# Will this change to a Trainium2 kernel pass its check?

The kernel runs 3 model parts in a row (ditxl, bertb, codegen350) on the 8 cores of one Trainium2 chip. It is written with Tile and Bass and kept as a source tree under src/, which a build step joins into one file. The check builds it, runs it in the instruction-level simulator with the race detector on, and compares the outputs with a reference. The source before the change passes.

## The change

~~~diff
--- a/src/common/attn.py
+++ b/src/common/attn.py
@@ -105,22 +105,22 @@
         maximum(k, a, 1, i)
         t_tile(k, a, 0, i)
         exp(k, a, 0, i)
+        if i == 0 and first:
+            first()
+        if i == 2 and second:
+            second()
         if i:
             pv(k, a, 0, i - 1)
-    if first:
-        first()
+    if third:
+        third()
     row(k, a, 1, 0)
     empty_row(k, a, 1, 0, k.dve)
     pv(k, a, 0, n - 1)
     row(k, a, 1, 1)
     empty_row(k, a, 1, 1, k.dve)
-    if second:
-        second()
     for i in range(n):
         t_tile(k, a, 1, i)
         exp(k, a, 1, i)
-        if i == 1 and third:
-            third()
         if i:
             pv(k, a, 1, i - 1)
         else:
--- a/src/ditxl/heads.py
+++ b/src/ditxl/heads.py
@@ -8,7 +8,7 @@
 def run(k):
     a, s, pe = heads(k), k.s, k.pe
     tile = lambda i: (attn.s_tile(k, a, 0, i), attn.maximum(k, a, 0, i))
-    b0, b1 = a.o_banks
+    bank = a.o_banks[1]
     qkv.tokens(k)
     columns.columns(k, 4)
     qkv.turn(k, 0)
@@ -28,5 +28,8 @@
     attn.row(k, a, 0, 0)
     attn.empty_row(k, a, 0, 0, k.act)
     pe.wait_ge(s.qv_act, 2)
-    attn.second_half(k, a, lambda: mod.second_sums(k, b1), lambda: mod.second_rest(k, b1), lambda: (columns.second_biases(k), mod.second_rows(k, b0)))
+    mod.second_sums(k, bank)
+    attn.second_half(
+        k, a, lambda: mod.second_rest(k, bank), lambda: (columns.second_biases(k), mod.second_rows(k, bank)),
+        lambda: pe.wait_ge(s.md_dve, 9))
 
--- a/src/ditxl/mod.py
+++ b/src/ditxl/mod.py
@@ -82,7 +82,6 @@
     rest(k, k.bank(bank), k.t.d_wm2b, c.M2, c.WM2 + 1, k.t.d_m2, 4)
 def second_rows(k, bank):
     t = k.t
-    k.pe.wait_ge(k.s.at_mix, 2)
     rows(k, k.bank(bank), c.M2, t.d_m2, t.d_m2r, 4, 7)
     exchange.gather(k, t.d_m2a[:], t.d_m2r[:], k.s.x_m2, "R b f -> S b R f")
 def second_total(k, bank):
~~~

## Review

Nothing has been printed yet beyond the change itself, which moves three hooks in src/common/attn.py and the bank given to second_rows. This look asks what second_half, pv, row, exp and maximum do and which semaphores they wait on.

~~~text
$ cat -n src/common/attn.py | sed -n '1,80p'
1	from src.common.kernel import ACT, ALU, AX
2	class Heads:
3	    def __init__(self, n, e, aug, scale, slots, o_banks, qT, kT, vA, pT, nmax, rec, mix, base):
4	        self.n, self.e, self.aug, self.scale, self.slots, self.o_banks = n, e, aug, scale, slots, o_banks
5	        self.qT, self.kT, self.vA, self.pT, self.nmax, self.rec, self.mix = qT, kT, vA, pT, nmax, rec, mix
6	        self.b = base
7	def slot(k, a, r):
8	    return k.bank(a.slots[r % 3], 2 if a.n > 4 else 1)
9	def spans(a):
10	    return [(x, min(512, 128 * a.n - x)) for x in range(0, 128 * a.n, 512)]
11	def s_tile(k, a, h, i):
12	    s, pe, n, b = k.s, k.pe, a.n, a.b
13	    if h == 0 and i >= 3:
14	        pe.wait_ge(s.at_max, b["max"] + i - 2)
15	    elif h == 1 and i == 0:
16	        pe.wait_ge(s.at_max, b["max"] + n - 1)
17	    elif h == 1 and i == 1:
18	        pe.wait_ge(s.at_row, b["row"] + 1 + (n > 4))
19	    elif h == 1:
20	        pe.wait_ge(s.at_exp, b["exp"] + i - 1)
21	    r = i if h == 0 else n + 1 + 2 * i
22	    ps = slot(k, a, r)
23	    for x, w in spans(a):
24	        last = pe.matmul(ps[:, x : x + w], a.qT[h][:, 128 * i : 128 * i + 128], a.kT[h][:, x : x + w], start=True, stop=True)
25	    last.then_inc(s.at_pe, 1)
26	def maximum(k, a, h, i):
27	    s, dve, n = k.s, k.dve, a.n
28	    r = i if h == 0 else n + 1 + 2 * i
29	    dve.wait_ge(s.at_pe, a.b["pe"] + seen(a, r))
30	    dve.reduce_max(a.nmax[:, h * n + i : h * n + i + 1], slot(k, a, r)[:, : 128 * n], axis=AX.X, negate=True).then_inc(s.at_max, 1)
31	def parts(a):
32	    return (0, 4, a.n) if a.n > 4 else (0, 0, a.n)
33	def row(k, a, h, p):
34	    s, pe, n, b = k.s, k.pe, a.n, a.b
35	    r = n if h == 0 else 3 * n + 1
36	    first, last = parts(a)[p : p + 2]
37	    if p == 0 and h == 0:
38	        pe.wait_ge(s.at_max, b["max"] + n - 2)
39	    elif p == 0:
40	        pe.wait_ge(s.at_exp, b["exp"] + n - 1)
41	    if first == last:
42	        return
43	    pe.wait_ge(s.at_max, b["max"] + n * h + last)
44	    ps = slot(k, a, r)
45	    for i in range(first, last):
46	        mm = pe.matmul(ps[a.aug : a.aug + 1, 128 * i : 128 * i + 128], a.nmax[:, h * n + i : h * n + i + 1], k.t.ident[:], start=True, stop=True)
47	    mm.then_inc(s.at_pe, 1)
48	def empty_row(k, a, h, p, engine):
49	    n = a.n
50	    r = n if h == 0 else 3 * n + 1
51	    first, last = (128 * x for x in parts(a)[p : p + 2])
52	    if first == last:
53	        return
54	    engine.wait_ge(k.s.at_pe, a.b["pe"] + seen(a, r) - 1 + (p == 1))
55	    out, ps = a.qT[h][a.aug : a.aug + 1, first:last], slot(k, a, r)[a.aug : a.aug + 1, first:last]
56	    done = engine.copy(out, ps) if engine is k.act else engine.tensor_copy(out, ps)
57	    done.then_inc(k.s.at_row, 1)
58	def seen(a, r):
59	    more = a.n > 4
60	    return r + 1 + more * ((r >= a.n) + (r >= 3 * a.n + 1))
61	def t_tile(k, a, h, i):
62	    s, pe, n, b = k.s, k.pe, a.n, a.b
63	    if i == 0:
64	        pe.wait_ge(s.at_row, b["row"] + (h + 1) * (1 + (n > 4)))
65	    if h == 0:
66	        pe.wait_ge(s.at_max, b["max"] + n + i)
67	    elif i == 1:
68	        pe.wait_ge(s.at_exp, b["exp"] + n)
69	    elif i >= 3:
70	        pe.wait_ge(s.at_exp, b["exp"] + n + i - 2)
71	    r = n + 2 + 2 * i if h == 0 else 3 * n + 2 + i
72	    ps = slot(k, a, r)
73	    for x, w in spans(a):
74	        last = pe.matmul(ps[:, x : x + w], a.kT[h][:, 128 * i : 128 * i + 128], a.qT[h][:, x : x + w], start=True, stop=True)
75	    last.then_inc(s.at_pe, 1)
76	def exp(k, a, h, i):
77	    s, act, n = k.s, k.act, a.n
78	    r = n + 2 + 2 * i if h == 0 else 3 * n + 2 + i
79	    act.wait_ge(s.at_pe, a.b["pe"] + seen(a, r))
80	    act.activation(a.pT[:, h, i, :], slot(k, a, r)[:, : 128 * n], ACT.Exp, scale=a.scale).then_inc(s.at_exp, 1)
~~~

The lines printed show slot, the waits of s_tile, row and t_tile on at_max, at_row and at_exp, and the wait of exp on at_pe; pv and second_half come after line 80. This look asks where pv starts, which bank it writes, and what it waits on.

~~~text
$ cat -n src/common/attn.py | sed -n '81,160p'
81	def pv(k, a, h, i):
82	    s, pe, n = k.s, k.pe, a.n
83	    pe.wait_ge(s.at_exp, a.b["exp"] + h * n + i + 1)
84	    w = a.e + 1
85	    o = k.bank(a.o_banks[h])
86	    for j in range(n):
87	        last = pe.matmul(o[:, w * j : w * j + w], a.pT[:, h, i, 128 * j : 128 * j + 128], a.vA[:, i, h, :w], start=i == 0 and j == 0, stop=i == n - 1, skip_group_check=True)
88	    if i == n - 1:
89	        last.then_inc(s.at_pv, 1)
90	def finish(k, a, h):
91	    s, dve, n, w = k.s, k.dve, a.n, a.e + 1
92	    o = k.bank(a.o_banks[h])[:, : n * w].rearrange("p (j w) -> p j w", w=w)
93	    dve.wait_ge(s.at_pv, a.b["pv"] + h + 1)
94	    if h == 1:
95	        dve.wait_ge(s.at_mix, a.b["mix"] + 2)
96	    dve.reciprocal(a.rec[:], o[:, :, a.e : a.e + 1]).then_inc(s.at_mix, 1)
97	    dve.wait_ge(s.at_mix, a.b["mix"] + 2 * h + 1)
98	    dve.tensor_mul(a.mix[:, :, a.e * h : a.e * h + a.e], o[:, :, : a.e], a.rec[:].to_broadcast([128, n, a.e])).then_inc(s.at_mix, 1)
99	def second_half(k, a, first=None, second=None, third=None):
100	    n = a.n
101	    row(k, a, 0, 1)
102	    empty_row(k, a, 0, 1, k.act)
103	    for i in range(n):
104	        s_tile(k, a, 1, i)
105	        maximum(k, a, 1, i)
106	        t_tile(k, a, 0, i)
107	        exp(k, a, 0, i)
108	        if i:
109	            pv(k, a, 0, i - 1)
110	    if first:
111	        first()
112	    row(k, a, 1, 0)
113	    empty_row(k, a, 1, 0, k.dve)
114	    pv(k, a, 0, n - 1)
115	    row(k, a, 1, 1)
116	    empty_row(k, a, 1, 1, k.dve)
117	    if second:
118	        second()
119	    for i in range(n):
120	        t_tile(k, a, 1, i)
121	        exp(k, a, 1, i)
122	        if i == 1 and third:
123	            third()
124	        if i:
125	            pv(k, a, 1, i - 1)
126	        else:
127	            finish(k, a, 0)
128	    pv(k, a, 1, n - 1)
129	    finish(k, a, 1)
~~~

The first eighty lines of src/common/attn.py show the slots in use by three-way rotation and waits per tile. This look asks how second_sums, second_rest and second_rows in src/ditxl/mod.py work and which semaphores they use.

~~~text
$ cat -n src/ditxl/mod.py | sed -n '1,80p'
1	from src.common import exchange
2	from src.common.kernel import ACT, ALU, BF
3	from src.common.setup import IDENT
4	from src.common.stream import RING
5	from src.ditxl import config as c
6	def cond(k, bank):
7	    t, s = k.t, k.s
8	    k.pe.wait_ge(s.su_pool, IDENT)
9	    k.pe.wait_ge(s.rows_m, 32)
10	    ps = k.bank(bank, dt=BF)[:, :2]
11	    k.pe.transpose(ps, t.d_cond[:], t.ident[:2, :2]).then_inc(s.md_pe, 1)
12	    k.dve.wait_ge(s.md_pe, 1)
13	    k.dve.tensor_copy(t.d_cc[:], ps).then_inc(s.md_dve, 1)
14	    k.act.wait_ge(s.md_dve, 1)
15	    k.act.activation(t.d_th[:], t.d_cc[:], ACT.Tanh, scale=0.5).then_inc(s.md_act, 1)
16	    k.dve.wait_ge(s.md_dve, 1)
17	    k.dve.tensor_scalar(t.d_half[:], t.d_cc[:], 0.5, None, ALU.mult).then_inc(s.md_dve, 1)
18	def silu(k):
19	    t, s = k.t, k.s
20	    k.dve.wait_ge(s.md_dve, 2)
21	    k.dve.wait_ge(s.md_act, 1)
22	    k.dve.scalar_tensor_tensor(t.d_silu[:], t.d_th[:], 1.0, t.d_half[:], ALU.add, ALU.mult).then_inc(s.md_dve, 1)
23	def sums(k, ps, w, blocks, load):
24	    t, s, pe = k.t, k.s, k.pe
25	    pe.wait_ge(k.ring[load % RING], 16 * (load // RING + 1))
26	    pe.wait_ge(s.md_dve, 3)
27	    for b in blocks:
28	        pe.matmul(ps[:, b : b + 1], w[:, 128 * b : 128 * b + 128], t.d_silu[:, 0:1], start=b == 0, stop=False, skip_group_check=True)
29	def rest(k, ps, w, n, load, mine, pe_at):
30	    t, s, pe, dve = k.t, k.s, k.pe, k.dve
31	    pe.wait_ge(k.ring[load % RING], 16 * (load // RING + 1))
32	    for b in range(n):
33	        last = pe.matmul(ps[:, b : b + 1], w[:, 128 * b : 128 * b + 128], t.d_silu[:16, 1:2], start=False, stop=True, skip_group_check=True)
34	    last.then_inc(s.md_pe, 1)
35	    dve.wait_ge(s.md_pe, pe_at + 1)
36	    dve.tensor_copy(mine[:], ps[:, :n]).then_inc(s.md_dve, 1)
37	def rows(k, ps, n, mine, out, pe_at, dve_at):
38	    t, s, pe, dve = k.t, k.s, k.pe, k.dve
39	    pe.wait_ge(s.md_dve, dve_at + 1)
40	    pe.wait_ge(s.su_pool, IDENT + 1)
41	    pe.matmul(ps[:n, :128], mine[:], t.ident_f[:], start=True, stop=True).then_inc(s.md_pe, 1)
42	    dve.wait_ge(s.md_pe, pe_at + 2)
43	    dve.tensor_copy(out[:], ps[:n, :128]).then_inc(s.md_dve, 1)
44	    k.pool.wait_ge(s.md_dve, dve_at + 2)
45	def total(k, bank, n, every, sem, dve_at):
46	    t, s, pe = k.t, k.s, k.pe
47	    pe.wait_ge(sem, exchange.RECV)
48	    pe.wait_ge(s.md_dve, dve_at + 2)
49	    for r in range(8):
50	        last = pe.matmul(k.bank(bank)[:, :n], every[:, r, :], t.ident_f[:n, :n], start=r == 0, stop=r == 7)
51	    last.then_inc(s.md_pe, 1)
52	def first(k, bank):
53	    t, ps = k.t, k.bank(bank)
54	    sums(k, ps, t.d_wm1, range(c.M1), c.WM1)
55	    rest(k, ps, t.d_wm1b, c.M1, c.WM1 + 1, t.d_m1, 1)
56	    rows(k, ps, c.M1, t.d_m1, t.d_m1r, 1, 3)
57	    exchange.gather(k, t.d_m1a[:], t.d_m1r[:], k.s.x_m1, "R b f -> S b R f")
58	def first_total(k, bank):
59	    total(k, bank, c.M1, k.t.d_m1a, k.s.x_m1, 3)
60	def first_columns(k, bank):
61	    t, s, dve = k.t, k.s, k.dve
62	    ps = k.bank(bank)
63	    dve.wait_ge(s.md_pe, 4)
64	    dve.wait_ge(s.b1_dve, 1)
65	    dve.tensor_add(t.d_sh1[:], ps[:, 0:9], t.d_b1[:, 0:9]).then_inc(s.md_dve, 1)
66	    dve.tensor_add(t.d_sc1[:], ps[:, 9:18], t.d_b1[:, 9:18]).then_inc(s.md_dve, 1)
67	def apply_first(k):
68	    t, s, dve, act = k.t, k.s, k.dve, k.act
69	    dve.wait_ge(s.md_dve, 7)
70	    dve.wait_ge(s.ln_ev, c.NT)
71	    act.wait_ge(s.md_dve, 7)
72	    act.wait_ge(s.ln_ev, c.NT)
73	    for j in range(c.KC):
74	        sc, sh = t.d_sc1[:, j : j + 1], t.d_sh1[:, j : j + 1]
75	        if j % 3 == 2:
76	            act.activation(t.d_hT[:, j, :], t.d_xT[:, j, :], ACT.Identity, bias=sh, scale=sc).then_inc(s.md_ha, 1)
77	        else:
78	            dve.tensor_scalar(t.d_hT[:, j, :], t.d_xT[:, j, :], sc, sh, ALU.mult, ALU.add).then_inc(s.md_h, 1)
79	def second_sums(k, bank):
80	    sums(k, k.bank(bank), k.t.d_wm2, range(c.M2), c.WM2)
~~~

pv for head 1 writes o_banks[1] and is called at lines 125 and 128, and rows writes md_pe, then md_dve, with a pool wait at dve_at + 2. This look asks what the remaining second-phase functions in src/ditxl/mod.py read and wait on.

~~~text
$ cat -n src/ditxl/mod.py | sed -n '79,130p'
79	def second_sums(k, bank):
80	    sums(k, k.bank(bank), k.t.d_wm2, range(c.M2), c.WM2)
81	def second_rest(k, bank):
82	    rest(k, k.bank(bank), k.t.d_wm2b, c.M2, c.WM2 + 1, k.t.d_m2, 4)
83	def second_rows(k, bank):
84	    t = k.t
85	    k.pe.wait_ge(k.s.at_mix, 2)
86	    rows(k, k.bank(bank), c.M2, t.d_m2, t.d_m2r, 4, 7)
87	    exchange.gather(k, t.d_m2a[:], t.d_m2r[:], k.s.x_m2, "R b f -> S b R f")
88	def second_total(k, bank):
89	    t, s, dve = k.t, k.s, k.dve
90	    total(k, bank, c.M2, t.d_m2a, s.x_m2, 7)
91	    b = t.d_cols
92	    dve.wait_ge(s.md_pe, 7)
93	    dve.wait_ge(s.co_dve, 3)
94	    dve.tensor_add(t.d_mod[:].rearrange("p m f -> p (m f)"), k.bank(bank)[:, : c.M2], t.d_bm[:]).then_inc(s.md_dve, 1)
95	    dve.wait_ge(s.md_dve, 10)
96	    dve.tensor_mul(t.d_mbo[:], t.d_mod[:, 0, :], b[:, c.B_O : c.B_O + 9]).then_inc(s.md_dve, 1)
97	    dve.tensor_mul(t.d_mbd[:], t.d_mod[:, 3, :], b[:, c.B_DOWN : c.B_DOWN + 9]).then_inc(s.md_dve, 1)
~~~

second_sums was seen at lines 79 and 80 of src/ditxl/mod.py. This look asks in what order the run function of src/ditxl/heads.py places all work before and after second_half, and which banks it names.

~~~text
$ cat -n src/ditxl/heads.py | sed -n '1,60p'
1	from src.common import attn
2	from src.ditxl import config as c
3	from src.ditxl import columns, mod, qkv
4	def heads(k):
5	    t = k.t
6	    zero = dict(pe=0, max=0, row=0, exp=0, pv=0, mix=0)
7	    return attn.Heads(c.NT, c.E, c.AUG, c.SCALE, (0, 2, 6), (4, 5), (t.d_qT0, t.d_qT1), (t.d_kT0, t.d_kT1), t.d_vA, t.d_pT, t.d_nmax, t.d_rec, t.d_mix, zero)
8	def run(k):
9	    a, s, pe = heads(k), k.s, k.pe
10	    tile = lambda i: (attn.s_tile(k, a, 0, i), attn.maximum(k, a, 0, i))
11	    b0, b1 = a.o_banks
12	    qkv.tokens(k)
13	    columns.columns(k, 4)
14	    qkv.turn(k, 0)
15	    qkv.empty_turn(k, k.act, 0, 0), qkv.empty_turn(k, k.dve, 1, 0)
16	    qkv.turn(k, 1)
17	    qkv.empty_turn(k, k.act, 0, 1), qkv.empty_turn(k, k.act, 1, 1)
18	    pe.wait_ge(s.qt_dve, 1)
19	    tile(0)
20	    pe.wait_ge(s.qt_act, 2)
21	    tile(1)
22	    pe.wait_ge(s.qt_act, 3)
23	    tile(2)
24	    pe.wait_ge(s.co_dve, 1)
25	    qkv.v(k, 0)
26	    tile(3), tile(4), tile(5)
27	    qkv.v(k, 1)
28	    attn.row(k, a, 0, 0)
29	    attn.empty_row(k, a, 0, 0, k.act)
30	    pe.wait_ge(s.qv_act, 2)
31	    attn.second_half(k, a, lambda: mod.second_sums(k, b1), lambda: mod.second_rest(k, b1), lambda: (columns.second_biases(k), mod.second_rows(k, b0)))
~~~

The hook parameters first, second and third sit in a shared file, so other callers could be altered too. This look asks which lines of src/ call second_half or name o_banks, at_mix, or the count md_dve.

~~~text
$ grep -rnE 'second_half|o_banks|at_mix|md_dve|second_rows|second_rest|second_sums|second_total|second_biases' src
src/ditxl/columns.py:19:def second_biases(k):
src/ditxl/mod.py:13:    k.dve.tensor_copy(t.d_cc[:], ps).then_inc(s.md_dve, 1)
src/ditxl/mod.py:14:    k.act.wait_ge(s.md_dve, 1)
src/ditxl/mod.py:16:    k.dve.wait_ge(s.md_dve, 1)
src/ditxl/mod.py:17:    k.dve.tensor_scalar(t.d_half[:], t.d_cc[:], 0.5, None, ALU.mult).then_inc(s.md_dve, 1)
src/ditxl/mod.py:20:    k.dve.wait_ge(s.md_dve, 2)
src/ditxl/mod.py:22:    k.dve.scalar_tensor_tensor(t.d_silu[:], t.d_th[:], 1.0, t.d_half[:], ALU.add, ALU.mult).then_inc(s.md_dve, 1)
src/ditxl/mod.py:26:    pe.wait_ge(s.md_dve, 3)
src/ditxl/mod.py:36:    dve.tensor_copy(mine[:], ps[:, :n]).then_inc(s.md_dve, 1)
src/ditxl/mod.py:39:    pe.wait_ge(s.md_dve, dve_at + 1)
src/ditxl/mod.py:43:    dve.tensor_copy(out[:], ps[:n, :128]).then_inc(s.md_dve, 1)
src/ditxl/mod.py:44:    k.pool.wait_ge(s.md_dve, dve_at + 2)
src/ditxl/mod.py:48:    pe.wait_ge(s.md_dve, dve_at + 2)
src/ditxl/mod.py:65:    dve.tensor_add(t.d_sh1[:], ps[:, 0:9], t.d_b1[:, 0:9]).then_inc(s.md_dve, 1)
src/ditxl/mod.py:66:    dve.tensor_add(t.d_sc1[:], ps[:, 9:18], t.d_b1[:, 9:18]).then_inc(s.md_dve, 1)
src/ditxl/mod.py:69:    dve.wait_ge(s.md_dve, 7)
src/ditxl/mod.py:71:    act.wait_ge(s.md_dve, 7)
src/ditxl/mod.py:79:def second_sums(k, bank):
src/ditxl/mod.py:81:def second_rest(k, bank):
src/ditxl/mod.py:83:def second_rows(k, bank):
src/ditxl/mod.py:85:    k.pe.wait_ge(k.s.at_mix, 2)
src/ditxl/mod.py:88:def second_total(k, bank):
src/ditxl/mod.py:94:    dve.tensor_add(t.d_mod[:].rearrange("p m f -> p (m f)"), k.bank(bank)[:, : c.M2], t.d_bm[:]).then_inc(s.md_dve, 1)
src/ditxl/mod.py:95:    dve.wait_ge(s.md_dve, 10)
src/ditxl/mod.py:96:    dve.tensor_mul(t.d_mbo[:], t.d_mod[:, 0, :], b[:, c.B_O : c.B_O + 9]).then_inc(s.md_dve, 1)
src/ditxl/mod.py:97:    dve.tensor_mul(t.d_mbd[:], t.d_mod[:, 3, :], b[:, c.B_DOWN : c.B_DOWN + 9]).then_inc(s.md_dve, 1)
src/ditxl/own.py:6:    pe.wait_ge(s.md_dve, 10)
src/ditxl/own.py:13:    dve.wait_ge(s.md_dve, 12)
src/ditxl/heads.py:11:    b0, b1 = a.o_banks
src/ditxl/heads.py:31:    attn.second_half(k, a, lambda: mod.second_sums(k, b1), lambda: mod.second_rest(k, b1), lambda: (columns.second_biases(k), mod.second_rows(k, b0)))
src/ditxl/oproj.py:12:    k.pool.wait_ge(s.at_mix, 4)
src/schedule.py:35:    mod.second_total(k, 4)
src/schedule.py:63:    k.pe.wait_ge(k.s.at_mix, 8)
src/common/attn.py:3:    def __init__(self, n, e, aug, scale, slots, o_banks, qT, kT, vA, pT, nmax, rec, mix, base):
src/common/attn.py:4:        self.n, self.e, self.aug, self.scale, self.slots, self.o_banks = n, e, aug, scale, slots, o_banks
src/common/attn.py:85:    o = k.bank(a.o_banks[h])
src/common/attn.py:92:    o = k.bank(a.o_banks[h])[:, : n * w].rearrange("p (j w) -> p j w", w=w)
src/common/attn.py:95:        dve.wait_ge(s.at_mix, a.b["mix"] + 2)
src/common/attn.py:96:    dve.reciprocal(a.rec[:], o[:, :, a.e : a.e + 1]).then_inc(s.at_mix, 1)
src/common/attn.py:97:    dve.wait_ge(s.at_mix, a.b["mix"] + 2 * h + 1)
(47 lines in all)
~~~

The change drops pe.wait_ge at_mix 2; schedule.py line 35 calls second_total on bank 4, which is o_banks[0] and is read by finish for head 0. This look asks what stands between second_half and line 35, and on which banks.

~~~text
$ cat -n src/schedule.py | sed -n '1,75p'
1	from concourse import mybir
2	from src.bertb import ff, qkv as bqkv
3	from src.bertb import heads as bheads
4	from src.bertb import oproj as boproj
5	from src.bertb import out as bout
6	from src.codegen350 import ff as cff
7	from src.codegen350 import keys, rot, scores
8	from src.codegen350 import qkv as cqkv
9	from src import stream_order as stream
10	from src.codegen350.load import COUNTS
11	from src.plan import FIRST, LOADED, SCORES, SECOND, SUM
12	from src.common import exchange, setup
13	from src.common.warm import warm
14	from src.ditxl import columns, down, heads, ln1, load, mod, oproj, out, own, qkv, up
15	BF, ACT = mybir.dt.bfloat16, mybir.ActivationFunctionType
16	def first_vectors(k):
17	    mod.silu(k)
18	    load.short_rows(k)
19	    columns.first_biases(k, 6)
20	    mod.first(k, 7)
21	    load.late_rows(k)
22	def start(k):
23	    k.act.preload_act_table_set("exp_and_others")
24	    setup.constants(k)
25	    load.early(k)
26	    qkv.fixed(k)
27	    mod.cond(k, 7)
28	    k.act.preload_act_table_set("natural_log_exp_and_others")
29	    ln1.ln1(k, lambda: first_vectors(k), lambda: mod.first_total(k, 7))
30	    mod.first_columns(k, 7)
31	    mod.apply_first(k)
32	def ditxl(k):
33	    heads.run(k)
34	    oproj.send_mix(k)
35	    mod.second_total(k, 4)
36	    own.own_rows(k, 4)
37	    bqkv.columns(k, 4)
38	    warm(k, 6, 4)
39	    oproj.project(k, 0), oproj.ln2_start(k, 0), oproj.ln2_end(k, 0), oproj.send_h2(k, 0)
40	    oproj.project(k, 1)
41	    up.up(k, 0)
42	    oproj.ln2_start(k, 1)
43	    up.up(k, 1)
44	    oproj.ln2_end(k, 1), oproj.send_h2(k, 1)
45	    k.act.preload_act_table(ACT.Gelu_apprx_tanh)
46	    up.up(k, 2)
47	    bqkv.fixed(k)
48	    down.residual(k, 0)
49	    down.down(k, 0, 0, 6)
50	    down.down(k, 0, 6, 9)
51	    down.total(k, 0, 0), bqkv.hand_over(k, 0)
52	    down.total(k, 0, 1), bqkv.hand_over(k, 1)
53	    for m in range(2):
54	        up.late(k, m, m + 1), up.gelu(k, 1, m, m + 1)
55	    k.act.preload_act_table_set("natural_log_exp_and_others")
56	def bertb(k):
57	    bqkv.products(k), bqkv.empty(k)
58	    bheads.run(k, lambda: (down.total(k, 0, 2), boproj.residual(k)))
59	    boproj.send_mix(k, 8)
60	    up.late(k, 2, 3)
61	    k.pe.wait_ge(k.s.up_act, 6)
62	    up.late(k, 3, 1)
63	    k.pe.wait_ge(k.s.at_mix, 8)
64	    keys.turns(k, 0, (0, 4, 5))
65	    keys.turned(k, k.pe, 3)
66	    boproj.project(k)
67	    k.pe.wait_ge(k.s.up_act, 7)
68	    up.late(k, 4, 2, 0, 4)
69	    boproj.ln_start(k)
70	    up.late(k, 4, 2, 4)
71	    boproj.ln_end(k)
72	    warm(k, 0, 6)
73	    rot.ranks(k), rot.masks(k)
74	    k.act.preload_act_table(ACT.Gelu_apprx_tanh)
75	    up.gelu(k, 1, 2, 3), up.gelu(k, 1, 3, 1), up.gelu(k, 1, 4, 2)
~~~

A gather over exchange follows rows in second_rows, with a pool wait ahead of it. This look asks which queue and engine the gather uses and what it waits on.

~~~text
$ cat -n src/common/exchange.py | sed -n '1,70p'
1	from concourse.replica_groups import CoreAddress, get_dma_mask_from_physical, logical_to_physical_core_id
2	RECV = 16
3	SENT = 16
4	TO0 = 4
5	def gather(k, every, mine, sem, pattern, sent=None):
6	    k.pool.remote_dma_broadcast_einops(every, mine, sem, sent or k.s.sent, repeat=pattern)
7	def scatter(k, every, mine, sem, pattern, sent=None):
8	    k.pool.remote_dma_broadcast_einops(every, mine, sem, sent or k.s.sent, rearrange=pattern)
9	def to_rank0(k, dst_of, src, sem, sent, own):
10	    for arm in k.pool.switch_core_id(n=128):
11	        rank = arm.logical % 8
12	        if rank == 0:
13	            k.pool.dma_start(dst_of(0), src).then_inc(own, 16)
14	            continue
15	        here = logical_to_physical_core_id(arm.logical)
16	        there = logical_to_physical_core_id(arm.logical - rank)
17	        mask, engines = get_dma_mask_from_physical(here, there), 0
18	        for bit in range(16):
19	            if mask >> bit & 1 and bin(engines).count("1") < TO0:
20	                engines |= 1 << bit
21	        peer = CoreAddress.from_physical(there)
22	        k.pool.remote_dma(dst_of(rank), src, sem, sent, peer.pnc, peer.rid, engines)
23	def wait_rank0(engine, sems, sends, sent, own):
24	    for arm in engine.switch_core_id(n=128):
25	        if arm.logical % 8:
26	            engine.wait_ge(sent, sends * TO0)
27	            continue
28	        engine.wait_ge(own, 16 * sends)
29	        for sem in sems:
30	            engine.wait_ge(sem, 7 * TO0)
~~~

heads.py calls qkv.v between the score tiles of head 0 and waits on qv_act 2 just before second_half. This look asks which banks qkv.v and qkv.turn use, since bank 5 is now written earlier.

~~~text
$ cat -n src/ditxl/qkv.py | sed -n '1,70p'
1	from src.common.kernel import ACT, ALU
2	from src.common.stream import RING
3	from src.ditxl import config as c
4	TILE_BANK = (6, 7, 0, 1, 2, 3)
5	V_BANK = (4, 5)
6	TURN_BANK = ((6, 0), (2, 6))
7	def fixed(k):
8	    t, s, pool = k.t, k.s, k.pool
9	    todo = [(t.d_vA[:, :, :, c.E : c.E + 1], 1.0)] + [(v[64:128, :], 0.0) for v in (t.d_qT0, t.d_kT0, t.d_qT1, t.d_kT1)]
10	    todo += [(v[c.AUG : c.AUG + 1, :], 1.0) for v in (t.d_kT0, t.d_kT1)]
11	    pool.wait_ge(s.su_pool, 9)
12	    for i, (out, value) in enumerate(todo):
13	        pool.wait_ge(s.su_fix, i)
14	        pool.memset(out, value).then_inc(s.su_fix, 1)
15	FIXED = 7
16	def tokens(k):
17	    t, s, pe = k.t, k.s, k.pe
18	    pe.wait_ge(s.w_q, 16)
19	    pe.wait_ge(k.ring[c.WK % RING], 16 * (c.WK // RING + 1))
20	    for j in range(c.KC):
21	        pe.wait_ge((s.md_h, s.md_h, s.md_ha)[j % 3], (2 * (j // 3) + 1, 2 * (j // 3) + 2, j // 3 + 1)[j % 3])
22	        for n in range(c.NT):
23	            last = pe.matmul(k.bank(TILE_BANK[n])[:, :288], t.d_hT[:, j, 128 * n : 128 * n + 128], t.d_wqkv[:, 0:2, j, :], start=j == 0, stop=j == c.KC - 1)
24	            if j == c.KC - 1:
25	                last.then_inc(s.qk_pe, 1)
26	    for n in range(c.NT):
27	        engine, done = ((k.act, s.qk_act), (k.dve, s.qk_dve))[n % 2]
28	        engine.wait_ge(s.qk_pe, n + 1)
29	        src = k.bank(TILE_BANK[n])[:, :288]
30	        (engine.copy(t.d_qk[:, n, :], src) if engine is k.act else engine.tensor_copy(t.d_qk[:, n, :], src)).then_inc(done, 1)
31	def v(k, u):
32	    t, s, pe, act = k.t, k.s, k.pe, k.act
33	    if u == 0:
34	        pe.wait_ge(s.w_v, 16)
35	    ps = k.bank(V_BANK[u])
36	    for i in range(3):
37	        for j in range(c.KC):
38	            n = 128 * (3 * u + i)
39	            last = pe.matmul(ps[:, 144 * i : 144 * i + 144], t.d_hT[:, j, n : n + 128], t.d_wqkv[:, 2, j, :], start=j == 0, stop=j == c.KC - 1)
40	    last.then_inc(s.qv_pe, 1)
41	    act.wait_ge(s.qv_pe, u + 1)
42	    act.copy(t.d_vA[:, 3 * u : 3 * u + 3, :, : c.E], ps[:, :432].rearrange("p (i h e) -> p i h e", i=3, h=2)).then_inc(s.qv_act, 1)
43	def turn(k, h):
44	    t, s, pe = k.t, k.s, k.pe
45	    pe.wait_ge(s.qk_act, 3)
46	    pe.wait_ge(s.qk_dve, 3)
47	    for i in range(2):
48	        if (h, i) == (1, 1):
49	            pe.wait_ge(s.qt_act, 1)
50	        ps = k.bank(TURN_BANK[h][i], 2)
51	        for n in range(c.NT):
52	            at = 144 * i + c.E * h
53	            last = pe.matmul(ps[: c.E, 128 * n : 128 * n + 128], t.d_qk[:, n, at : at + c.E], t.ident[:], start=True, stop=True)
54	        last.then_inc(s.qt_pe, 1)
55	def empty_turn(k, engine, i, h):
56	    t, s = k.t, k.s
57	    out = ((t.d_qT0, t.d_qT1), (t.d_kT0, t.d_kT1))[i][h][: c.E, :]
58	    at = (c.B_Q, c.B_K)[i] + h
59	    ps, bias = k.bank(TURN_BANK[h][i], 2)[: c.E, : c.T], t.d_cols[: c.E, at : at + 1]
60	    engine.wait_ge(s.co_dve, 1)
61	    engine.wait_ge(s.su_fix, FIXED)
62	    engine.wait_ge(s.qt_pe, 2 * h + i + 1)
63	    if engine is k.act:
64	        engine.activation(out, ps, ACT.Identity, bias=bias).then_inc(s.qt_act, 1)
65	    else:
66	        engine.tensor_scalar(out, ps, bias, None, ALU.add).then_inc(s.qt_dve, 1)
~~~

The ring waits for WM2, now taken by second_sums directly ahead of second_half, and for WM2 + 1, taken by second_rest in the first hook, come earlier. This look asks in src/ditxl/load.py which queue loads them and what those loads wait for.

~~~text
$ cat -n src/ditxl/load.py | sed -n '1,70p'
1	from src.common.stream import RING, issue, issue_by_rank
2	from src.ditxl import config as c
3	def early(k):
4	    t, act, g = k.t, k.act, lambda n: k.ins["ditxl_" + n]
5	    act.wait_ge(k.s.su_pool, 1)
6	    act.dma_start(t.d_cond[0:1, :], g("cond")[:, 0:128]).then_inc(k.s.rows_m, 16)
7	    act.dma_start(t.d_cond[1:2, :16], g("cond")[:, 128:144]).then_inc(k.s.rows_m, 16)
8	    act.dma_start(t.d_rows1[:], g("b_mod")[0 : 2 * c.D].rearrange("(n p) -> n p", p=128)).then_inc(k.s.rows_1, 16)
9	def short_rows(k):
10	    t, g, x = k.t, lambda n: k.ins["ditxl_" + n].rearrange("(k p) n -> p k n", p=128), c.X[3]
11	    k.act.wait_ge(k.ring[x % RING], 16 * (x // RING + 1))
12	    k.act.dma_start(t.d_wqkv[:, 0], g("w_q")).then_inc(k.s.w_q, 16)
13	def late_rows(k):
14	    g = k.ins["ditxl_w_v"].rearrange("(k p) n -> p k n", p=128)
15	    k.pool.wait_ge(k.s.x_m1, 16)
16	    k.pool.dma_start(k.t.d_wqkv[:, 2], g).then_inc(k.s.w_v, 16)
17	def rows(k):
18	    t, sp, g = k.t, k.sp, lambda n: k.ins["ditxl_" + n]
19	    sp.wait_ge(k.s.su_pool, 2)
20	    r = t.d_rows
21	    whole = lambda at, v, n: sp.dma_start(r[at : at + n, :], v.rearrange("(n p) -> n p", p=128)).then_inc(k.s.rows_d, 16)
22	    for i, n in ((c.B_Q, "q"), (c.B_K, "k")):
23	        sp.dma_start(r[i : i + 2, : c.E], g("b_" + n).rearrange("(h e) -> h e", e=c.E)).then_inc(k.s.rows_d, 16)
24	    whole(c.B_MOD, g("b_mod")[2 * c.D :], 36)
25	    whole(c.B_V, g("b_v"), 9)
26	    whole(c.B_O, g("b_o"), 9)
27	    whole(c.B_DOWN, g("b_down"), 9)
28	    whole(c.B_UP, g("b_up")[0:512], 4)
29	    sp.dma_start(r[c.B_UP + 4 : c.B_UP + 5, :64], g("b_up")[512:576].rearrange("(n p) -> n p", p=64)).then_inc(k.s.rows_d, 16)
30	ROW_DMAS = 8
31	def first(k):
32	    t, g = k.t, lambda n: k.ins["ditxl_" + n]
33	    x, wm, one = g("x").rearrange("(p j) d -> p j d", j=c.NT), g("w_mod"), 128 * c.M1
34	    tile = lambda j: (t.d_x[:, j, :], x[:, j, :])
35	    issue(k, c.X[0], [tile(0), tile(1), (t.d_wm1[:], wm[0:128, :one]), (t.d_wm1b[:], wm[128:144, :one]), tile(2), tile(3), tile(4), tile(5)])
36	    k.sp.wait_ge(k.s.x_m1, 16)
37	    issue(k, c.WK, [(t.d_wqkv[:, 1], g("w_k").rearrange("(k p) n -> p k n", p=128))])
38	def second(k):
39	    t, g = k.t, lambda n: k.ins["ditxl_" + n]
40	    kp = lambda w: w.rearrange("(k p) n -> p k n", p=128)
41	    wm, one, wo, wdn = g("w_mod"), 128 * c.M1, kp(g("w_o")), g("w_down")
42	    xr = g("x").rearrange("(h r l) d -> r h l d", h=2, r=8)
43	    issue(k, c.WO, [(t.d_wo[:, :5, :], wo[:, :5, :]), (t.d_wo[:, 5:, :], wo[:, 5:, :])])
44	    issue(k, c.WUP, [(t.d_wup[:], kp(g("w_up"))), (t.d_wdn[:, :4, :], kp(wdn[0:512, :])), (t.d_wdn[:64, 4, :], wdn[512:576, :])])
45	    k.sp.wait_ge(k.s.md_h, 6)
46	    k.sp.wait_ge(k.s.md_ha, 3)
47	    issue(k, c.WM2, [(t.d_wm2[:], wm[0:128, one:]), (t.d_wm2b[:], wm[128:144, one:])])
48	    issue_by_rank(k, c.XO, 2, lambda r: [(t.d_xo[c.L * h : c.L * (h + 1), :], xr[r, h]) for h in range(2)])
~~~

load.py lines 45 and 46 tie WM2 to md_h and md_ha, and load.py uses issue for the ring semaphores. This look asks how src/common/stream.py orders loads and whether a load of WM2 can wait on an attention result.

~~~text
$ grep -rnE . src/common/stream.py
1:RING = 8
2:NAMES = [f"stream{i}" for i in range(RING)]
3:def issue(k, first, loads):
4:    for i, (dst, src) in enumerate(loads, first):
5:        if i >= RING:
6:            k.sp.wait_ge(k.ring[i % RING], 16 * (i // RING))
7:        k.sp.dma_start(dst, src).then_inc(k.ring[i % RING], 16)
8:def issue_by_rank(k, first, count, loads_of):
9:    for i in range(first, first + count):
10:        if i >= RING:
11:            k.sp.wait_ge(k.ring[i % RING], 16 * (i // RING))
12:    for arm in k.sp.switch_core_id(n=128):
13:        for i, (dst, src) in enumerate(loads_of(arm.logical % 8), first):
14:            k.sp.dma_start(dst, src).then_inc(k.ring[i % RING], 16)
~~~

The wait dropped from PE is at_mix 2. This look asks for every wait or increment on at_pv and at_mix, to see whether PE or Pool meets finish for head 0 elsewhere before second_total.

~~~text
$ grep -rnE 'at_mix|at_pv|x_m2|x_m1' src
src/ditxl/mod.py:57:    exchange.gather(k, t.d_m1a[:], t.d_m1r[:], k.s.x_m1, "R b f -> S b R f")
src/ditxl/mod.py:59:    total(k, bank, c.M1, k.t.d_m1a, k.s.x_m1, 3)
src/ditxl/mod.py:85:    k.pe.wait_ge(k.s.at_mix, 2)
src/ditxl/mod.py:87:    exchange.gather(k, t.d_m2a[:], t.d_m2r[:], k.s.x_m2, "R b f -> S b R f")
src/ditxl/mod.py:90:    total(k, bank, c.M2, t.d_m2a, s.x_m2, 7)
src/ditxl/load.py:15:    k.pool.wait_ge(k.s.x_m1, 16)
src/ditxl/load.py:36:    k.sp.wait_ge(k.s.x_m1, 16)
src/ditxl/oproj.py:12:    k.pool.wait_ge(s.at_mix, 4)
src/schedule.py:63:    k.pe.wait_ge(k.s.at_mix, 8)
src/common/attn.py:89:        last.then_inc(s.at_pv, 1)
src/common/attn.py:93:    dve.wait_ge(s.at_pv, a.b["pv"] + h + 1)
src/common/attn.py:95:        dve.wait_ge(s.at_mix, a.b["mix"] + 2)
src/common/attn.py:96:    dve.reciprocal(a.rec[:], o[:, :, a.e : a.e + 1]).then_inc(s.at_mix, 1)
src/common/attn.py:97:    dve.wait_ge(s.at_mix, a.b["mix"] + 2 * h + 1)
src/common/attn.py:98:    dve.tensor_mul(a.mix[:, :, a.e * h : a.e * h + a.e], o[:, :, : a.e], a.rec[:].to_broadcast([128, n, a.e])).then_inc(s.at_mix, 1)
src/common/sems.py:3:    "w_q w_v b1_pe b1_dve rows_m rows_1 rows_d co_pe co_dve md_pe md_act md_dve md_h md_ha x_m1 x_m2 sd_st sd_ag sd_act ln_nm ln_ev ln_tp qk_pe qk_act qk_dve qv_pe qv_act qt_pe qt_act qt_dve own_pe own_dve "
src/common/sems.py:14:NAMES = ["su_pool", "su_fix", "enda", "got0", "end1", "got1", "end", "end2", "late_q", "late_u", "late_f", "late_v", "sent", "sent_h2", "sent_ff", "sent0", "own0", "sent1", "own1", "sent2", "own2", "at_pe", "at_max", "at_row", "at_exp", "at_pv", "at_mix", *DITXL, *BERTB, *CODEGEN350, *STREAM]
src/stream_order.py:16:    wait(s.at_pv, 2)
src/bertb/oproj.py:12:def send_mix(k, at_mix):
src/bertb/oproj.py:13:    k.pool.wait_ge(k.s.at_mix, at_mix)
~~~

The grep answered the last question: the PE waits on at_mix in src/ are mod.py line 85, which the change removes, and schedule.py line 63, which comes later. x_m2 is fed by the gather, issued after md_dve 9. Does the check report bank 4 between finish and second_total?

## Verdict

1. The change moves the second_sums, second_rest and second_rows work ahead, puts rows in bank 5 and removes PE's wait on at_mix 2 (mod.py line 85).
2. Bank 5: qv_act 2 (heads.py line 30) orders sums after the qkv.v copy; md_dve 8 orders rows after the d_m2 copy; md_dve 9, waited for in third, orders pv of head 1 after the d_m2r copy. Closed.
3. Blocking: DVE waits for md_pe 5 and 6 behind maxima whose s_tiles stand earlier on PE. WM2 loads wait for md_h, md_ha and older ring loads (load.py lines 45-47, stream.py line 6). No cycle is seen in these lines; stream_order.py was not opened.
4. Bank 4: finish(0) reads o_banks[0] on DVE (attn.py lines 92-98). second_total(k, 4) then writes bank 4 from PE (schedule.py line 35, mod.py line 50). Before, PE had passed at_mix 2, which follows both reads. Now PE waits for x_m2 and md_dve 9 (mod.py lines 47-48). The md_dve increment stands ahead of finish(0) on DVE, and the gather follows only that count (line 44). at_mix 4 in oproj.py line 12 is a Pool wait, behind that gather. The t_tile and pv waits of head 1 are on at_row, from copies before finish(0), and on at_exp, from ACT.
5. Nothing orders the reads before the matmul: this weighs most, and it fires as a data race on PSUM bank 4.

Forecast: data race.

## The check

~~~text
tile_stack_ditxl_bertb_codegen350.py: 43 modules, 1851 lines
E   concourse.bass_interp.WorkerRaceCondition: Worker process crashed during simulation: 2 (exit code 1), 3 (exit code 1), 4 (exit code 1), 5 (exit code 1), 6 (exit code 1), 7 (exit code 1), 8 (exit code 1)
E   Worker 2 raised bass_rust.PsumBankConflict: PSUM bank conflict (core 1): PE WRITE(banks) and the earlier DVE READ(banks) both use PSUM bank 4, partitions 0-31, and nothing orders them: the earlier instruction is DVE instruction #70 and engine PE is only synchronized with DVE instructions through #68. Two engines may not access one 2048-byte PSUM bank within the same 32-partition quadrant at the same time, reads included and whether or not their bytes overlap (here partitions 0-127 on DVE and 0-127 on PE): the bank is one single-ported RAM per partition and the hardware does not arbitrate. On trn2 the NEFF runs to completion and NRT reports TRAINIUM_NC_ERROR_TYPE_PSUM_COLLISION (NRT_EXEC_COMPLETED_WITH_ERR, code 1004), a colliding read can return corrupted data and a colliding Activation or DVE write is mostly dropped; measured for every pairing of a PE write, an Activation read or write and a DVE read or write in one block, clean across quadrants and across banks. Order the two with a semaphore wait, or put them on different banks. (neuron-cc's scheduler fences such pairs, in a p
E   Prior Instruction I-2250 : DVE TensorTensor wait:S[at_mix]>=1 out=[dt.bfloat16@timed_kernel/d_mix_180_set:[[864, 128], [144, 6], [1, 72]]] in=[dt.float32@banks_set+2048:[[4096, 128], [73, 6], [1, 72]], dt.float32@timed_kernel/d_rec_122_set:[[6, 128], [1, 6], [0, 72]]] op=AluOpType.mult  update:S[at_mix]++1 layer=timed_kernel
E   Current Instruction I-2327 :  PE Matmult wait:S[md_dve]>=9 out=[dt.float32@banks_set+2048:[[4096, 128], [1, 36]]] in=[dt.float32@timed_kernel/ident_f_96_set:[[128, 36], [1, 36]], dt.float32@timed_kernel/d_m2a_191_set:[[1024, 36], [1, 128]]] start_tensor_calc=True stop_tensor_calc=False tile_size=(64, 128) tile_position=(0, 0)  layer=timed_kernel
E   Prior READ AP: PhysicalAccessPattern(ap=[[4096, 128], [73, 6], [1, 72]], offset=2048, dtype=dt.float32, dynamic_ap_info=None, memref='banks', memsetref='banks_set', shape_register=None, bass_ap=None)
E   Current WRITE AP: PhysicalAccessPattern(ap=[[4096, 128], [1, 36]], offset=2048, dtype=dt.float32, dynamic_ap_info=None, memref='banks', memsetref='banks_set', shape_register=None, bass_ap=None)
E   Prior Instruction Traceback:
E     File "test_sim_stack_ditxl_bertb_codegen350.py", line 1161, in test_tile_stack_ditxl_bertb_codegen350
E       _rtest()
E     File "test_sim_stack_ditxl_bertb_codegen350.py", line 867, in test_tile_stack_ditxl_bertb_codegen350
E       _ret = tile_stack_ditxl_bertb_codegen350_kernel(tc, ins, outs)
E     File "src/main.py:27, in tile_stack_ditxl_bertb_codegen350_kernel
E       schedule__program(k)
E     File "src/schedule.py:152, in schedule__program
E       schedule__ditxl(k)
E     File "src/schedule.py:33, in schedule__ditxl
E       ditxl_heads__run(k)
E     File "src/ditxl/heads.py:32, in ditxl_heads__run
E       common_attn__second_half(
E     File "src/common/attn.py:127, in common_attn__second_half
E       common_attn__finish(k, a, 0)
E     File "src/common/attn.py:98, in common_attn__finish
E       dve.tensor_mul(a.mix[:, :, a.e * h : a.e * h + a.e], o[:, :, : a.e], a.rec[:].to_broadcast([128, n, a.e])).then_inc(s.at_mix, 1)
E   Current Instruction Traceback:
E     File "test_sim_stack_ditxl_bertb_codegen350.py", line 1161, in test_tile_stack_ditxl_bertb_codegen350
E       _rtest()
E     File "test_sim_stack_ditxl_bertb_codegen350.py", line 867, in test_tile_stack_ditxl_bertb_codegen350
E       _ret = tile_stack_ditxl_bertb_codegen350_kernel(tc, ins, outs)
E     File "src/main.py:27, in tile_stack_ditxl_bertb_codegen350_kernel
E       schedule__program(k)
E     File "src/schedule.py:152, in schedule__program
E       schedule__ditxl(k)
E     File "src/schedule.py:35, in schedule__ditxl
E       ditxl_mod__second_total(k, 4)
E     File "src/ditxl/mod.py:89, in ditxl_mod__second_total
E       ditxl_mod__total(k, bank, ditxl_config__M2, t.d_m2a, s.x_m2, 7)
E     File "src/ditxl/mod.py:50, in ditxl_mod__total
E       last = pe.matmul(k.bank(bank)[:, :n], every[:, r, :], t.ident_f[:n, :n], start=r == 0, stop=r == 7)
E   (The other workers' errors are in this exception's `raised`, and on stderr.)
1 failed
~~~

## Finding the cause

The check answers the last question: it reports bank 4, with the DVE multiply of finish as the earlier reader and the matmul of second_total as the writer. This run asks whether a PE wait for at_mix 2 ahead of that matmul clears the report and lets the kernel pass.

The message names a PSUM bank conflict: the PE matmul of second_total (src/ditxl/mod.py line 50) writes bank 4 while the DVE multiply of finish for head 0 (src/common/attn.py line 98), its earlier reader, is not ordered before it. PE is synchronized with DVE through instruction 68, and the reader is 70. PE waits there for md_dve 9, whose increment is the d_m2r copy of rows; the change moved that copy into the i == 2 turn of the first loop, ahead of finish(0). The gather that feeds x_m2 waits for the same count. The deleted line k.pe.wait_ge(k.s.at_mix, 2) in second_rows had also ordered this later reuse of bank 4, not just the rows matmul that moved to bank 5.

~~~diff
--- a/src/ditxl/mod.py
+++ b/src/ditxl/mod.py
@@ -86,6 +86,7 @@
     exchange.gather(k, t.d_m2a[:], t.d_m2r[:], k.s.x_m2, "R b f -> S b R f")
 def second_total(k, bank):
     t, s, dve = k.t, k.s, k.dve
+    k.pe.wait_ge(s.at_mix, 2)
     total(k, bank, c.M2, t.d_m2a, s.x_m2, 7)
     b = t.d_cols
     dve.wait_ge(s.md_pe, 7)
~~~

The check likely passes. PE then reaches the bank 4 matmul after both at_mix increments of finish(0), which needs at_pv 1 from a pv already ahead on PE, so no cycle arises. The earlier hooks stay where the change put them, and no other conflict is expected.

~~~text
tile_stack_ditxl_bertb_codegen350.py: 43 modules, 1852 lines
Relative error of output 0 in the simulator: 2.491e-03
Relative error of output 1 in the simulator: 5.698e-03
Relative error of output 2 in the simulator: 7.306e-03
1 passed
~~~

## Why

In src/ditxl/mod.py the change deleted PE's wait for at_mix 2 from second_rows; through src/ditxl/heads.py and src/common/attn.py it moved the d_m2r copy of second_rows ahead of finish for head 0 on DVE. second_total writes bank 4, which that finish reads. Its own waits, x_m2 and md_dve 9, no longer covered those reads, since the copy that brings md_dve to 9 had stood after finish and now came before it. The check reported a PsumBankConflict on bank 4 between the DVE multiply and the PE matmul; with the at_mix 2 wait placed in second_total and nothing else altered, it passed. No run isolates the deletion from the move.

Bank 4 was reused without a conflict where PE had waited for finish's at_mix count, and with one where PE waited only for counts reached without finish.

Read before the verdict: src/common/attn.py:1-80, src/common/attn.py:81-160, src/ditxl/mod.py:1-80, src/ditxl/mod.py:79-130, src/ditxl/heads.py:1-60, src/schedule.py:1-75, src/common/exchange.py:1-70, src/ditxl/qkv.py:1-70, src/ditxl/load.py:1-70.
